# Will this change to a Trainium2 kernel pass its check?

The kernel runs 3 model parts in a row (lintf, moonenc, read2) on the 8 cores of one Trainium2 chip. It is written with Tile and Bass and kept as a source tree under src/, which a build step joins into one file. The check builds it, runs it in the instruction-level simulator with the race detector on, and compares the outputs with a reference. The source before the change passes.

## The change

~~~diff
--- a/src/common/arena.py
+++ b/src/common/arena.py
@@ -12,12 +12,12 @@
 TOTAL = 212832
 BANKS, PAIRED = 8, 4
 PSUM = {
-    "lintf.flip": (0, 1, 2, 3),
-    "lintf.sums": (5, 4, 7, 5),
-    "lintf.qkv": (4, 5), "lintf.heads": 7,
-    "lintf.rows": 6,
-    "lintf.scores": (0, 1, 2, 3),
-    "lintf.mix": (6, 4, 5),
+    "lintf.flip": (0, 1),
+    "lintf.sums": (5, 6, 7, 5),
+    "lintf.qkv": (2, 3), "lintf.heads": 5,
+    "lintf.rows": 4,
+    "lintf.scores": 6, "lintf.state": 7,
+    "lintf.mix": (0, 1, 0),
     "lintf.project": (0, 1), "lintf.norm2": (2, 3),
     "lintf.up": (0, 1, 2, 3, 4, 5, 6, 7), "lintf.down": (0, 1, 2, 3),
     "lintf.finish": (0, 1),
--- a/src/common/stream.py
+++ b/src/common/stream.py
@@ -1,17 +1,17 @@
 from src.common.core import whole
-RING = 10
+RING = 16
 class Stream:
     def __init__(self, k):
         self.k = k
         self.ring = [k.tc.alloc_semaphore(f"load{r}") for r in range(RING)]
-    def run(self, name, first, loads, pace=0, queues=1):
+    def run(self, name, first, loads, pace=0, queues=(0,)):
         k, done = self.k, {}
         with k.tc.tile_critical(name=name, done=done):
             if pace:
                 k.nc.sync.wait_ge(k.pace, pace)
             for n, (tensor, dst, src) in enumerate(loads):
                 slot, turn = (first + n) % RING, n // RING
-                queue = (k.nc.sync, k.nc.scalar)[n % queues]
+                queue = (k.nc.sync, k.nc.scalar)[queues[n % len(queues)]]
                 if turn:
                     queue.wait_ge(self.ring[slot], 16 * turn)
                 queue.dma_start(out=dst, in_=src).then_inc(self.ring[slot], 16)
--- a/src/lintf/attend.py
+++ b/src/lintf/attend.py
@@ -1,4 +1,5 @@
-from src.common import norms
+from src.common.arena import PSUM
+from src.common import warm
 from src.common.core import whole
 from src.lintf import fold, mix, norm1, qkv, scores
 from src.lintf.config import HEAD
@@ -11,121 +12,125 @@
         pool(k, t)
         finish(k, t, done)
         whole(done)
-def attend(k, t, i):
-    for n in scores.pieces(i):
-        scores.multiply(k, t, n)
 def tensor(k, t):
-    fold.columns(k, t, 0)
+    for which in range(2):
+        fold.columns(k, t, which)
+    warm.inline(k, PSUM["lintf.qkv"][1], 6)
+    fold.six(k, t)
     norm1.flip(k, t, 0)
-    fold.columns(k, t, 1)
+    fold.six_more(k, t)
     norm1.flip(k, t, 1)
-    fold.six(k, t)
+    qkv.project(k, t, 0)
+    norm1.turn(k, t, 0)
     norm1.flip(k, t, 2)
-    fold.six_more(k, t)
-    qkv.project(k, t, 0)
+    qkv.complete(k, t, 0)
+    qkv.project(k, t, 1)
+    norm1.turn(k, t, 1)
     norm1.flip(k, t, 3)
-    norm1.turn(k, t, 0)
-    qkv.project(k, t, 1)
-    qkv.complete(k, t, 0)
-    norm1.turn(k, t, 1)
+    qkv.complete(k, t, 1)
     norm1.flip(k, t, 4)
-    qkv.complete(k, t, 1)
-    norm1.flip(k, t, 5)
     for i in range(2, 6):
         qkv.project(k, t, i)
         norm1.turn(k, t, i)
         qkv.flip(k, t, i - 2)
-        if i >= 3:
-            attend(k, t, i - 3)
+        if i >= 4:
+            scores.multiply(k, t, i - 3)
         qkv.complete(k, t, i)
-    for i in range(3):
-        mix.weigh(k, t, i)
+        if i == 2:
+            norm1.flip(k, t, 5)
+        if i == 3:
+            scores.multiply(k, t, 0)
+        if i >= 4:
+            mix.weigh(k, t, i - 4)
     qkv.flip(k, t, 4)
-    for i in range(3, 5):
-        attend(k, t, i)
-        mix.weigh(k, t, i)
+    scores.multiply(k, t, 3)
+    mix.weigh(k, t, 2)
+    scores.multiply(k, t, 4)
+    qkv.flip(k, t, 5)
+    mix.weigh(k, t, 3)
     mix.flip(k, t, 0)
-    qkv.flip(k, t, 5)
-    attend(k, t, 5)
+    mix.weigh(k, t, 4)
+    scores.multiply(k, t, 5)
     mix.flip(k, t, 1)
     mix.weigh(k, t, 5)
     mix.flip(k, t, 2)
 def scalar(k, t):
-    norm1.evacuate(k, t, 0)
     fold.keep_bias(k, t)
     fold.weights(k, t, 0)
+    norm1.evacuate(k, t, 0)
+    fold.high_parts(k, t)
     norm1.evacuate(k, t, 1)
+    norm1.keep(k, t, 0)
     norm1.evacuate(k, t, 2)
-    fold.high_parts(k, t)
+    qkv.exp(k, t, 0)
+    norm1.keep(k, t, 1)
     norm1.evacuate(k, t, 3)
-    norm1.keep(k, t, 0)
-    norm1.keep(k, t, 1)
-    qkv.exp(k, t, 0)
+    qkv.exp(k, t, 1)
     norm1.evacuate(k, t, 4)
-    norm1.evacuate(k, t, 5)
-    qkv.exp(k, t, 1)
     for i in range(2, 6):
         norm1.keep(k, t, i)
         qkv.keep(k, t, i - 2)
-        if i == 5:
-            keep(k, t, 2, False)
         qkv.exp(k, t, i)
+        if i == 2:
+            norm1.evacuate(k, t, 5)
+        if i == 4:
+            scores.keep_state(k, t, 0)
     qkv.keep(k, t, 4)
-    keep(k, t, 3, False)
-    keep(k, t, 4, False)
-    mix.keep(k, t, 0)
+    scores.keep_state(k, t, 1)
     qkv.keep(k, t, 5)
-    keep(k, t, 5, False)
-    mix.keep(k, t, 1)
-    mix.keep(k, t, 2)
-def keep(k, t, i, masked):
-    for n in scores.pieces(i):
-        if scores.masked(n) == masked:
-            scores.keep(k, t, n)
+    for g in range(3):
+        mix.keep(k, t, g)
 def vector(k, t):
     fold.keep_gain(k, t)
+    fold.weights(k, t, 1)
+    fold.weights(k, t, 2)
     norm1.stats(k, t, 0)
-    fold.weights(k, t, 1)
     norm1.stats(k, t, 1)
+    fold.low_parts(k, t)
     norm1.stats(k, t, 2)
-    fold.low_parts(k, t)
     norm1.stats(k, t, 3)
     qkv.rows(k, t, 0)
     norm1.stats(k, t, 4)
     qkv.rows(k, t, 1)
     norm1.stats(k, t, 5)
     qkv.rows(k, t, 2)
+    qkv.rows(k, t, 3)
+    scores.keep(k, t, 0)
+    qkv.rows(k, t, 4)
+    scores.keep(k, t, 1)
+    scores.keep(k, t, 2)
+    qkv.rows(k, t, 5)
     for i in range(3, 6):
-        qkv.rows(k, t, i)
-        keep(k, t, i - 3, True)
-    for i in range(3, 6):
-        keep(k, t, i, True)
+        scores.keep(k, t, i)
         mix.divide(k, t, i - 3)
 def pool(k, t):
+    for h in range(2):
+        k.nc.gpsimd.memset(t.qT[HEAD - HEAD * h:2 * HEAD - HEAD * h, h, :], 0.0).then_inc(k.e0, 1)
+        k.nc.gpsimd.wait_ge(k.e0, h + 1)
     k.nc.gpsimd.memset(t.va[:, :, :, HEAD:], 1.0).then_inc(k.e0, 1)
-    fold.weights(k, t, 2)
     for i in range(6):
         norm1.parts(k, t, i)
 def finish(k, t, done):
     c, b, n = k.const, k.banks, k.norm
     done[(k.stat, 6)] = [n.st, n.mv, *t.x]
     done[(k.rsq, 30)] = [n.mv, n.root, n.power, n.shift, t.six]
-    done[(k.scaled, 6)] = [t.six, c.ident, b[6]]
-    done[(k.shift, 6)] = [t.rows, b[6]]
-    done[(k.flip, 9)] = [*t.x, c.ident, t.mix, *b[:4], b[4], b[5], b[6]]
-    done[(k.flip_a, 9)] = [t.xT, t.mixT, *b[:4], b[4], b[5], b[6]]
-    done[(k.e0, 2)] = [t.va, t.w[2], t.w_g, t.g_cols]
-    done[(k.e1, 3)] = [t.g_row, t.b_row, c.ones, *t.w, t.b6, t.sel, t.b_qkv, t.w_g, b[4], b[5], b[7]]
-    done[(k.e2, 3)] = [t.g_cols, t.w[1], t.w_g, t.high, t.low, t.pairs, b[5], b[7]]
-    done[(k.mm_a, 3)] = [t.b6, t.w[0], t.w_g, t.g_cols, t.high, b[4], b[7]]
-    done[(k.mm, 6)] = [t.xT, t.w_g, t.rows, t.pairs, b[4], b[5]]
-    done[(k.exp, 6)] = [t.e, t.one, n.shift, b[4], b[5]]
-    done[(k.top, 6)] = [t.qk, t.e, t.va, n.root, b[4], b[5]]
-    done[(k.val, 6)] = [t.qk, c.ident, b[7]]
-    done[(k.val_a, 6)] = [t.qkT, b[7]]
-    done[(k.score, len(scores.PIECES))] = [t.qkT, *b[:4]]
-    done[(k.score_a, scores.ready(5)[0])] = [t.sT, *b[:4]]
-    done[(k.score_d, scores.ready(5)[1])] = [t.sT, c.mask, *b[:4]]
-    done[(k.pv, 3)] = [t.sT, t.va, b[4], b[5], b[6]]
-    done[(k.pv_d, 3)] = [t.mix, n.st, b[4], b[5], b[6]]
+    done[(k.scaled, 6)] = [t.six, c.ident, b[4]]
+    done[(k.shift, 6)] = [t.rows, b[4]]
+    done[(k.flip, 9)] = [*t.x, c.ident, t.mix, b[0], b[1]]
+    done[(k.flip_a, 9)] = [t.xT, t.mixT, b[0], b[1]]
+    done[(k.e0, 3)] = [t.va, t.qT]
+    done[(k.e1, 3)] = [t.g_row, t.b_row, c.ones, *t.w, t.b6, t.sel, t.b_qkv, t.w_g, b[5], b[6], b[7]]
+    done[(k.e2, 4)] = [t.g_cols, *t.w[1:], t.w_g, t.high, t.low, t.pairs, b[5], b[7]]
+    done[(k.mm_a, 3)] = [t.b6, t.w[0], t.w_g, t.g_cols, t.high, b[6], b[7]]
+    done[(k.mm, 6)] = [t.xT, t.w_g, t.rows, t.pairs, b[2], b[3]]
+    done[(k.exp, 6)] = [t.e, t.one, n.shift, b[2], b[3]]
+    done[(k.top, 6)] = [t.qk, t.e, t.va, n.root, b[2], b[3]]
+    done[(k.val, 6)] = [t.qk, c.ident, b[5]]
+    done[(k.val_a, 6)] = [t.qT, t.kT, b[5]]
+    done[(k.score, 6)] = [t.qT, t.kT, b[6], b[7]]
+    done[(k.e3, 4)] = [t.qk, t.va, b[7]]
+    done[(k.pv_a, 2)] = [t.state, b[7]]
+    done[(k.score_d, 6)] = [t.sT, c.mask, b[6]]
+    done[(k.pv, 3)] = [t.sT, t.va, t.qT, t.state, b[0], b[1]]
+    done[(k.pv_d, 3)] = [t.mix, n.st, b[0], b[1]]
 
--- a/src/lintf/fold.py
+++ b/src/lintf/fold.py
@@ -19,21 +19,20 @@
 def keep_gain(k, t):
     k.nc.vector.wait_ge(k.e1, 1)
     k.nc.vector.tensor_copy(t.g_cols[:], k.banks[GAIN][:, :KT]).then_inc(k.e2, 1)
+    k.nc.vector.drain()
 def keep_bias(k, t):
     k.nc.scalar.wait_ge(k.e1, 2)
     src = k.banks[BIAS][:, :KT].unsqueeze(2).to_broadcast([128, KT, 3])
     k.nc.scalar.copy(t.b6[:, :, 3:], src).then_inc(k.mm_a, 1)
 def weights(k, t, j):
-    engine, event = ((k.nc.scalar, k.mm_a), (k.nc.vector, k.e2), (k.nc.gpsimd, k.e0))[j]
-    if j != 1:
-        engine.wait_ge(k.e2, 1)
     if j:
         gain = t.g_cols[:].unsqueeze(2).to_broadcast([128, KT, 128])
-        engine.tensor_tensor(t.w_g[:, :, j, :], t.w[j][:], gain, op=Alu.mult).then_inc(event, 1)
+        k.nc.vector.tensor_tensor(t.w_g[:, :, j, :], t.w[j][:], gain, op=Alu.mult).then_inc(k.e2, 1)
         return
+    k.nc.scalar.wait_ge(k.e2, 1)
     for n in range(KT):
-        put = flips.gain_out(engine, t.w_g[:, n, j, :], t.w[j][:, n, :], t.g_cols[:, n:n + 1])
-    put.then_inc(event, 1)
+        put = flips.gain_out(k.nc.scalar, t.w_g[:, n, j, :], t.w[j][:, n, :], t.g_cols[:, n:n + 1])
+    put.then_inc(k.mm_a, 1)
 def six(k, t):
     k.nc.tensor.wait_ge(k.mm_a, 1)
     out = k.banks[SIX][:6, :384]
@@ -43,7 +42,7 @@
         if j < 2:
             k.nc.tensor.matmul(out[:, 128 * j:128 * j + 128], t.sel[:1, 6:], k.const.ones[:1, :], start=False, stop=False)
 def six_more(k, t):
-    for event, count in ((k.mm_a, 2), (k.e2, 2), (k.e0, 2)):
+    for event, count in ((k.mm_a, 2), (k.e2, 3)):
         k.nc.tensor.wait_ge(event, count)
     out = k.banks[SIX][:6, :384]
     k.nc.tensor.matmul(out, t.sel[:1, 6:], t.b_qkv[:], start=False, stop=False)
--- a/src/lintf/mix.py
+++ b/src/lintf/mix.py
@@ -1,20 +1,24 @@
 from src.common.arena import PSUM
 from src.common import softmax
-from src.lintf import scores
+from src.common.products import product
 from src.lintf.config import DIV_EPS, HEAD
 BANKS = PSUM["lintf.mix"]
 GROUPS = ((0, 1, 2), (3, 4), (5,))
 FLIPS = 6
 def weigh(k, t, i):
     nc, g = k.nc, next(g for g, tiles in enumerate(GROUPS) if i in tiles)
-    for event, n in zip((k.score_a, k.score_d), scores.ready(i)):
-        if n:
-            nc.tensor.wait_ge(event, n)
+    nc.tensor.wait_ge(k.score_d, i + 1)
+    if i == 0:
+        nc.tensor.wait_ge(k.flip_a, FLIPS)
+    if i >= 2:
+        nc.tensor.wait_ge(k.pv_a, i // 2)
+    if i == GROUPS[2][0]:
+        nc.tensor.wait_ge(k.flip_a, FLIPS + 1)
     for h in range(2):
         at = ((i - GROUPS[g][0]) * 2 + h) * 65
-        for j in range(i + 1):
-            col = scores.at(i, h, j)
-            put = nc.tensor.matmul(k.banks[BANKS[g]][:, at:at + 65], t.sT[:, col:col + 128], t.va[:, j, h, :], start=j == 0, stop=j == i)
+        steps = [(t.sT[:, i, h, 128 * n:128 * n + 128], t.va[:, j, h, :]) for n, j in enumerate(range(i - i % 2, i + 1))]
+        steps += [(t.qT[:, h, 128 * i:128 * i + 128], t.state[:, p, :]) for p in range(i // 2)]
+        put = product(k, k.banks[BANKS[g]][:, at:at + 65], steps)
     if i == GROUPS[g][-1]:
         put.then_inc(k.pv, 1)
 def divide(k, t, g):
--- a/src/lintf/norm1.py
+++ b/src/lintf/norm1.py
@@ -4,12 +4,12 @@
 from src.lintf.config import EPS, KT
 ROWS = PSUM["lintf.rows"]
 def flip(k, t, i):
-    if i >= 4:
-        k.nc.tensor.wait_ge(k.flip_a, i - 3)
-    flips.flip(k, PSUM["lintf.flip"][i % 4], [t.x[i][:, n::KT] for n in range(KT)], 128).then_inc(k.flip, 1)
+    if i >= 2:
+        k.nc.tensor.wait_ge(k.flip_a, i - 1)
+    flips.flip(k, PSUM["lintf.flip"][i % 2], [t.x[i][:, n::KT] for n in range(KT)], 128).then_inc(k.flip, 1)
 def evacuate(k, t, i):
     k.nc.scalar.wait_ge(k.flip, i + 1)
-    src = k.half(PSUM["lintf.flip"][i % 4]).rearrange("p (n t) -> p n t", n=KT)
+    src = k.half(PSUM["lintf.flip"][i % 2]).rearrange("p (n t) -> p n t", n=KT)
     flips.copy_out(k.nc.scalar, t.xT[:, :, 128 * i:128 * i + 128], src).then_inc(k.flip_a, 1)
 def stats(k, t, i):
     for c in range(2):
--- a/src/lintf/plan.py
+++ b/src/lintf/plan.py
@@ -13,8 +13,9 @@
         ("sel", "table", 34016, (128, 12), BF), ("low", "table", 34048, (6, 1), F32), ("one", "table", 34080, (128, 1), F32),
         ("e", "table", 39936, (128, 3, 256), F32),
         ("w_g", "table", 43008, (128, 8, 3, 128), BF),
-        ("qk", "table", 49152, (128, 2, 256), BF),
-        ("g_row", "table", 50176, (1, 1024), BF), ("b_row", "table", 52224, (1, 1024), BF), ("b_qkv", "table", 54272, (1, 384), BF),
+        ("qk", "table", 49152, (128, 3, 256), BF),
+        ("g_row", "table", 36864, (1, 1024), BF), ("b_row", "table", 50688, (1, 1024), BF), ("b_qkv", "table", 52736, (1, 384), BF),
+        ("state", "table", 53504, (128, 2, 65), BF),
         ("g_cols", "const", 1440, (128, 8), F32),
         ("w_o", "flip", 0, (128, 8, 1024), BF),
         ("w_up", "flip", 16384, (128, 8, 512), BF),
@@ -22,9 +23,10 @@
         ("w_dn", "flip", 24576, (128, 4, 1024), BF),
         *((f"h2A{c}", "flip", 32768 + 3072 * c, (128, 8, 2, 96), BF) for c in range(4)),
         ("hidT", "flip", 45056, (128, 4, 6, 128), BF),
-        ("qkT", "flip", 51200, (128, 2, 768), BF),
+        ("kT", "flip", 51200, (128, 768), BF),
         ("part", "flip", 0, (96, 8, 1024), BF),
-        ("sT", "live", 0, (128, 5376), BF),
+        ("sT", "live", 0, (128, 6, 2, 256), BF),
+        ("qT", "live", 6144, (128, 2, 768), BF),
         *((f"yp{i}", "live", 2048 * i, (128, 1024), BF) for i in range(6)),
         ("va", "live", 12288, (128, 6, 2, 65), BF),
         ("mix", "live", 13856, (128, 6, 128), BF),
@@ -47,7 +49,8 @@
     x = [(t.x[i], t.x[i][:], ins["lintf_x"][128 * i:128 * i + 128, :]) for i in range(6)]
     w = [(t.w[j], t.w[j][:], ins["lintf_w_" + n].rearrange("(p k) n -> p k n", p=128)) for j, n in enumerate("qkv")]
     own = [(t.b_qkv, t.b_qkv[:, 128 * j:128 * j + 128], ins["lintf_b_" + n].rearrange("(o n) -> o n", o=1)) for j, n in enumerate("qkv")]
-    return rows + x[:2] + w + own + x[2:]
+    return [*rows, w[0], w[1], w[2], x[1], x[0], *own, *x[2:]]
+FIRST_QUEUES = (0, 1, 0, 1, 0, 1) + 8 * (0,)
 def later_loads(t, ins):
     loads = []
     for w, n, order, parts in ((t.w_o, "w_o", "(k p)", 4), (t.w_up, "w_mup", "(p k)", 2), (t.w_dn, "w_mdown", "(k p)", 2)):
--- a/src/lintf/qkv.py
+++ b/src/lintf/qkv.py
@@ -12,7 +12,7 @@
                            start=n == 0, stop=False)
 def complete(k, t, i):
     if i == 0:
-        k.nc.tensor.wait_ge(k.e2, 3)
+        k.nc.tensor.wait_ge(k.e2, 4)
     k.nc.tensor.wait_ge(k.shift, i + 1)
     k.nc.tensor.matmul(k.banks[BANKS[i % 2]][:, :384], t.rows[:, i, :], t.pairs[:], start=False, stop=True).then_inc(k.mm, 1)
 def exp(k, t, i):
@@ -24,17 +24,21 @@
 def rows(k, t, i):
     nc, ps, root = k.nc, k.banks[BANKS[i % 2]], k.norm.root[:, i:i + 1]
     nc.vector.wait_ge(k.exp, i + 1)
-    if i >= 2:
-        nc.vector.wait_ge(k.val, i - 1)
-    nc.vector.scalar_tensor_tensor(t.qk[:, i % 2, :], ps[:, :256], root, t.e[:, i % 3, :], op0=Alu.mult, op1=Alu.max)
+    if i >= 3:
+        nc.vector.wait_ge(k.val, i - 2)
+        nc.vector.wait_ge(k.e3, i - 2)
+    nc.vector.scalar_tensor_tensor(t.qk[:, i % 3, :], ps[:, :256], root, t.e[:, i % 3, :], op0=Alu.mult, op1=Alu.max)
     src = ps[:, 256:384].rearrange("p (h e) -> p h e", h=2)
     nc.vector.tensor_scalar(t.va[:, i, :, :HEAD], src, root, None, op0=Alu.mult).then_inc(k.top, 1)
 def flip(k, t, i):
     k.nc.tensor.wait_ge(k.top, i + 1)
     k.nc.tensor.wait_ge(k.val_a, i)
-    flips.flip(k, HEADS, [t.qk[:, i % 2, 128 * j:128 * j + 128] for j in range(2)], 128).then_inc(k.val, 1)
+    flips.flip(k, HEADS, [t.qk[:, i % 3, 128 * j:128 * j + 128] for j in range(2)], 128).then_inc(k.val, 1)
 def keep(k, t, i):
+    tile = slice(128 * i, 128 * i + 128)
     k.nc.scalar.wait_ge(k.val, i + 1)
-    src = k.half(HEADS)[:, :256].rearrange("p (j t) -> p j t", j=2)
-    flips.copy_out(k.nc.scalar, t.qkT[:, :, 128 * i:128 * i + 128], src).then_inc(k.val_a, 1)
+    for h in range(2):
+        rows = slice(HEAD * h, HEAD * h + HEAD)
+        k.nc.scalar.copy(t.qT[rows, h, tile], k.half(HEADS)[rows, :128])
+    k.nc.scalar.copy(t.kT[:, tile], k.half(HEADS)[:, 128:256]).then_inc(k.val_a, 1)
 
--- a/src/lintf/scores.py
+++ b/src/lintf/scores.py
@@ -1,38 +1,38 @@
 from src.common.arena import PSUM
 from src.common.core import Alu
-BANKS = PSUM["lintf.scores"]
-PIECES = [(i, h, *span) for i in range(6) for span in ([(0, i - 1)] if i >= 2 else []) + [(max(i - 1, 0), i + 1)] for h in range(2)]
-def masked(n):
-    i, _, _, last = PIECES[n]
-    return last == i + 1
-def count(n):
-    return sum(masked(m) == masked(n) for m in range(n + 1))
-def at(i, h, j):
-    return 128 * (i * (i + 1) + h * (i + 1) + j)
-def pieces(i):
-    return [n for n, piece in enumerate(PIECES) if piece[0] == i]
-def multiply(k, t, n):
-    nc, (i, h, first, last) = k.nc, PIECES[n]
+from src.lintf.config import HEAD
+BANK, STATE = PSUM["lintf.scores"], PSUM["lintf.state"]
+PAIRS = 2
+def multiply(k, t, i):
+    nc, odd = k.nc, i % 2
     nc.tensor.wait_ge(k.val_a, i + 1)
-    if n == 0:
-        nc.tensor.wait_ge(k.flip_a, 6)
-    if n >= 4:
-        nc.tensor.wait_ge((k.score_a, k.score_d)[masked(n - 4)], count(n - 4))
-    rows = slice(64 * h, 64 * h + 64)
-    for j in range(first, last):
-        put = nc.tensor.matmul(k.banks[BANKS[n % 4]][:, 128 * (j - first):128 * (j - first) + 128], t.qkT[rows, 1, 128 * j:128 * j + 128],
-                               t.qkT[rows, 0, 128 * i:128 * i + 128], start=True, stop=True)
+    if i == 0:
+        nc.tensor.wait_ge(k.e0, 3)
+    nc.tensor.wait_ge(k.score_d, i)
+    for h in range(2):
+        for n, j in enumerate(range(i - odd, i + 1)):
+            at = 128 * ((1 + odd) * h + n)
+            put = nc.tensor.matmul(k.banks[BANK][:, at:at + 128], t.kT[:, 128 * j:128 * j + 128], t.qT[:, h, 128 * i:128 * i + 128],
+                                   start=True, stop=True)
     put.then_inc(k.score, 1)
-def keep(k, t, n):
-    nc, (i, h, first, last) = k.nc, PIECES[n]
-    width = 128 * (last - first)
-    dst, src = t.sT[:, at(i, h, first):at(i, h, first) + width], k.banks[BANKS[n % 4]][:, :width]
-    if masked(n):
-        nc.vector.wait_ge(k.score, n + 1)
-        nc.vector.tensor_tensor(dst, src, k.const.mask[:, 256 - width:], op=Alu.mult).then_inc(k.score_d, 1)
-    else:
-        nc.scalar.wait_ge(k.score, n + 1)
-        nc.scalar.copy(dst, src).then_inc(k.score_a, 1)
-def ready(i):
-    return tuple(sum(masked(n) == m and PIECES[n][0] <= i for n in range(len(PIECES))) for m in range(2))
+    if i < 2 * PAIRS:
+        for h in range(2):
+            add(k, t, i, h)
+def add(k, t, i, h):
+    if i == 2:
+        k.nc.tensor.wait_ge(k.pv_a, 1)
+    rows = slice(HEAD * h, HEAD * h + HEAD)
+    put = k.nc.tensor.matmul(k.banks[STATE][rows, :HEAD + 1], t.qk[:, i % 3, 128 + HEAD * h:128 + HEAD * h + HEAD], t.va[:, i, h, :],
+                             start=i % 2 == 0, stop=i % 2 == 1)
+    if h == 1:
+        put.then_inc(k.e3, 1)
+def keep_state(k, t, p):
+    k.nc.scalar.wait_ge(k.e3, 2 * p + 2)
+    k.nc.scalar.copy(t.state[:, p, :], k.banks[STATE][:, :HEAD + 1]).then_inc(k.pv_a, 1)
+def keep(k, t, i):
+    width = 128 * (1 + i % 2)
+    k.nc.vector.wait_ge(k.score, i + 1)
+    src = k.banks[BANK][:, :2 * width].rearrange("p (h t) -> p h t", h=2)
+    mask = k.const.mask[:, 256 - width:].unsqueeze(1).to_broadcast([128, 2, width])
+    k.nc.vector.tensor_tensor(t.sT[:, i, :, :width], src, mask, op=Alu.mult).then_inc(k.score_d, 1)
 
--- a/src/schedule.py
+++ b/src/schedule.py
@@ -17,12 +17,12 @@
 def program(k, lt, mt, rt, ins, outs):
     weights = stream.Stream(k)
     tables = read2_plan.table_loads(rt, ins)
-    n = weights.run("load_first", 0, lintf_plan.first_loads(lt, ins), queues=2)
-    pid = k.nc.sync.partition_id()
+    n = weights.run("load_first", 0, lintf_plan.first_loads(lt, ins), queues=lintf_plan.FIRST_QUEUES)
     norms.prepare(k)
     constants.prepare(k)
     fold.selectors(k, lt)
     n = weights.run("load_lintf", n, lintf_plan.later_loads(lt, ins) + moonenc_plan.qkvo_loads(mt, ins, 0))
+    pid = k.nc.sync.partition_id()
     small = lintf_plan.own_loads(lt, ins, pid) + constants.late_loads(k.const, ins) + moonenc_plan.angle_loads(mt, ins, pid)
     n = weights.run("load_small", n, small)
     lintf.attend_and_share(k, lt)
~~~

## Review

The change moves PSUM banks, SBUF offsets, semaphore counts and load queues. This look asks which tiles src/lintf/plan.py places in each region before the change, and at which offsets.

~~~text
$ cat -n src/lintf/plan.py | sed -n '1,80p'
1	import concourse.bass as bass
2	from src.common.core import BF, F32
3	def place(k):
4	    t = k.arena.place_all("lintf", [
5	        *((f"x{i}", "table", 2048 * i, (128, 1024), BF) for i in range(6)),
6	        ("xT", "table", 12288, (128, 8, 768), BF),
7	        *((f"w_{n}", "table", 24576 + 2048 * j, (128, 8, 128), BF) for j, n in enumerate("qkv")),
8	        ("high", "table", 30720, (6, 384), BF),
9	        ("pairs", "table", 31488, (6, 384), BF),
10	        ("rows", "table", 32256, (6, 6, 128), BF),
11	        ("six", "table", 33792, (128, 6, 6), BF),
12	        ("b6", "table", 33888, (128, 8, 6), BF),
13	        ("sel", "table", 34016, (128, 12), BF), ("low", "table", 34048, (6, 1), F32), ("one", "table", 34080, (128, 1), F32),
14	        ("e", "table", 39936, (128, 3, 256), F32),
15	        ("w_g", "table", 43008, (128, 8, 3, 128), BF),
16	        ("qk", "table", 49152, (128, 2, 256), BF),
17	        ("g_row", "table", 50176, (1, 1024), BF), ("b_row", "table", 52224, (1, 1024), BF), ("b_qkv", "table", 54272, (1, 384), BF),
18	        ("g_cols", "const", 1440, (128, 8), F32),
19	        ("w_o", "flip", 0, (128, 8, 1024), BF),
20	        ("w_up", "flip", 16384, (128, 8, 512), BF),
21	        ("b_up", "flip", 54272, (128, 4), F32),
22	        ("w_dn", "flip", 24576, (128, 4, 1024), BF),
23	        *((f"h2A{c}", "flip", 32768 + 3072 * c, (128, 8, 2, 96), BF) for c in range(4)),
24	        ("hidT", "flip", 45056, (128, 4, 6, 128), BF),
25	        ("qkT", "flip", 51200, (128, 2, 768), BF),
26	        ("part", "flip", 0, (96, 8, 1024), BF),
27	        ("sT", "live", 0, (128, 5376), BF),
28	        *((f"yp{i}", "live", 2048 * i, (128, 1024), BF) for i in range(6)),
29	        ("va", "live", 12288, (128, 6, 2, 65), BF),
30	        ("mix", "live", 13856, (128, 6, 128), BF),
31	        ("mixT", "mail", 0, (128, 8, 6, 16), BF),
32	        ("mixA", "mail", 1856, (128, 8, 96), BF),
33	        ("res", "live", 13856, (96, 1024), F32),
34	        *((f"h2T{c}", "mail", 384 * c, (128, 2, 96), BF) for c in range(4)),
35	        ("xr", "live", 21152, (96, 1024), BF),
36	        ("h2", "live", 19616, (96, 1024), BF),
37	        *((f"y0_{c}", "flip", 16384 + 1024 * c, (96, 512), BF) for c in range(2)),
38	    ])
39	    t.x = [getattr(t, f"x{i}") for i in range(6)]
40	    t.w = [t.w_q, t.w_k, t.w_v]
41	    t.y0 = [t.y0_0, t.y0_1]
42	    t.h2A, t.h2T = [t.h2A0, t.h2A1, t.h2A2, t.h2A3], [t.h2T0, t.h2T1, t.h2T2, t.h2T3]
43	    t.yp = [getattr(t, f"yp{i}") for i in range(6)]
44	    return t
45	def first_loads(t, ins):
46	    rows = [(t.g_row, t.g_row[:], ins["lintf_g_a"].rearrange("(o n) -> o n", o=1)), (t.b_row, t.b_row[:], ins["lintf_b_a"].rearrange("(o n) -> o n", o=1))]
47	    x = [(t.x[i], t.x[i][:], ins["lintf_x"][128 * i:128 * i + 128, :]) for i in range(6)]
48	    w = [(t.w[j], t.w[j][:], ins["lintf_w_" + n].rearrange("(p k) n -> p k n", p=128)) for j, n in enumerate("qkv")]
49	    own = [(t.b_qkv, t.b_qkv[:, 128 * j:128 * j + 128], ins["lintf_b_" + n].rearrange("(o n) -> o n", o=1)) for j, n in enumerate("qkv")]
50	    return rows + x[:2] + w + own + x[2:]
51	def later_loads(t, ins):
52	    loads = []
53	    for w, n, order, parts in ((t.w_o, "w_o", "(k p)", 4), (t.w_up, "w_mup", "(p k)", 2), (t.w_dn, "w_mdown", "(k p)", 2)):
54	        src = ins["lintf_" + n].rearrange(f"{order} n -> p k n", p=128)
55	        step = src.shape[1] // parts
56	        loads += [(w, w[:, c * step:(c + 1) * step, :], src[:, c * step:(c + 1) * step, :]) for c in range(parts)]
57	    return loads
58	def own_loads(t, ins, pid):
59	    return [(t.xr, t.xr[16 * i:16 * i + 16, :], ins["lintf_x"][bass.ds(pid * 16 + 128 * i, 16), :]) for i in range(6)]
~~~

The plan puts x, xT, weights, e, w_g and qk in the table region, with a gap between 34084 and 39936; the new g_row takes 36864. This look asks how src/common/arena.py sizes the regions and what it checks when it places a tile.

~~~text
$ cat -n src/common/arena.py | sed -n '1,80p'
1	from concourse import mybir
2	BF, F32 = mybir.dt.bfloat16, mybir.dt.float32
3	SIZE = {BF: 2, F32: 4}
4	REGIONS = {
5	    "const": (0, 6400),
6	    "mail": (6400, 3392),
7	    "moon": (9792, 66560),
8	    "table": (76352, 55296),
9	    "flip": (131648, 55296),
10	    "live": (186944, 25888),
11	}
12	TOTAL = 212832
13	BANKS, PAIRED = 8, 4
14	PSUM = {
15	    "lintf.flip": (0, 1, 2, 3),
16	    "lintf.sums": (5, 4, 7, 5),
17	    "lintf.qkv": (4, 5), "lintf.heads": 7,
18	    "lintf.rows": 6,
19	    "lintf.scores": (0, 1, 2, 3),
20	    "lintf.mix": (6, 4, 5),
21	    "lintf.project": (0, 1), "lintf.norm2": (2, 3),
22	    "lintf.up": (0, 1, 2, 3, 4, 5, 6, 7), "lintf.down": (0, 1, 2, 3),
23	    "lintf.finish": (0, 1),
24	    "moon.norm": (7, 5), "moon.k_q": (0, 2), "moon.v": (4, 5), "moon.heads": (3, 6),
25	    "moon.scores": (0, 1),
26	    "moon.rows": 4, "moon.by_token": 5, "moon.weights": (5, 6, 7),
27	    "moon.values": (0, 2), "moon.mix": (1, 3),
28	    "moon.project": 0, "moon.up": (1, 2, 3), "moon.down": 4,
29	    "read.enter": 0, "read.gate": 0, "read.roots": (1, 5), "read.hid": 2, "read.down": (3, 4),
30	    "read.logits": (0, 1, 2, 3), "read.flip": (4, 5), "read.out": (6, 7), "read.merge": (0, 4),
31	    "table": (0, 1, 2, 3),
32	    "idle": 6,
33	}
34	class Arena:
35	    def __init__(self, nc):
36	        self.nc, self.base, self.placed = nc, -(-nc.sbuf_base // 32) * 32, {}
37	        self.slab = nc.sbuf_tensor("slab", [128, TOTAL // 4], F32)
38	        self.slab.__enter__()
39	    def close(self):
40	        self.slab.__exit__(None, None, None)
41	    def place(self, name, region, at, shape, dtype):
42	        first, size = REGIONS[region]
43	        need = SIZE[dtype]
44	        for n in shape[1:]:
45	            need *= n
46	        assert at % 32 == 0 and at + need <= size, f"{name}: {at} + {need} bytes in {region} ({size})"
47	        assert name not in self.placed, name
48	        self.placed[name] = self.nc.alloc_sbuf_tensor_at(name, list(shape), dtype, offset=self.base + first + at)
49	        return self.placed[name]
50	    def place_all(self, prefix, rows):
51	        out = type(prefix, (), {})()
52	        for name, region, at, shape, dtype in rows:
53	            setattr(out, name, self.place(f"{prefix}_{name}", region, at, shape, dtype))
54	        return out
~~~

This look asks how src/lintf/fold.py builds selectors, gains, six and pairs, on which engines, waits and banks.

~~~text
$ cat -n src/lintf/fold.py | sed -n '1,80p'
1	from src.common.arena import PSUM
2	from src.common import constants, flips
3	from src.common.core import Alu
4	from src.common.products import product
5	from src.lintf.config import KT
6	GAIN, BIAS, SIX, MLP = PSUM["lintf.sums"]
7	def selectors(k, t):
8	    nc = k.nc
9	    for first, last, value in ((0, 3, -1.0), (3, 9, 0.0), (9, 12, 1.0)):
10	        nc.gpsimd.memset(t.sel[:, first:last], value)
11	    nc.gpsimd.memset(t.b6[:, :, :3], 0.0)
12	    nc.gpsimd.memset(t.one[:], 1.0)
13	    nc.vector.scalar_tensor_tensor(t.low[:], k.const.ident[:6, 2:3], -1.0, k.const.ident[:6, 5:6], op0=Alu.mult, op1=Alu.subtract)
14	def columns(k, t, which):
15	    row, bank = (t.g_row, t.b_row)[which], k.banks[(GAIN, BIAS)[which]]
16	    for n in range(KT):
17	        put = k.nc.tensor.matmul(bank[:, n:n + 1], row[:1, n::KT], k.const.ones[:1, :1], start=True, stop=True)
18	    put.then_inc(k.e1, 1)
19	def keep_gain(k, t):
20	    k.nc.vector.wait_ge(k.e1, 1)
21	    k.nc.vector.tensor_copy(t.g_cols[:], k.banks[GAIN][:, :KT]).then_inc(k.e2, 1)
22	def keep_bias(k, t):
23	    k.nc.scalar.wait_ge(k.e1, 2)
24	    src = k.banks[BIAS][:, :KT].unsqueeze(2).to_broadcast([128, KT, 3])
25	    k.nc.scalar.copy(t.b6[:, :, 3:], src).then_inc(k.mm_a, 1)
26	def weights(k, t, j):
27	    engine, event = ((k.nc.scalar, k.mm_a), (k.nc.vector, k.e2), (k.nc.gpsimd, k.e0))[j]
28	    if j != 1:
29	        engine.wait_ge(k.e2, 1)
30	    if j:
31	        gain = t.g_cols[:].unsqueeze(2).to_broadcast([128, KT, 128])
32	        engine.tensor_tensor(t.w_g[:, :, j, :], t.w[j][:], gain, op=Alu.mult).then_inc(event, 1)
33	        return
34	    for n in range(KT):
35	        put = flips.gain_out(engine, t.w_g[:, n, j, :], t.w[j][:, n, :], t.g_cols[:, n:n + 1])
36	    put.then_inc(event, 1)
37	def six(k, t):
38	    k.nc.tensor.wait_ge(k.mm_a, 1)
39	    out = k.banks[SIX][:6, :384]
40	    for j in range(3):
41	        for n in range(KT):
42	            k.nc.tensor.matmul(out[:, 128 * j:128 * j + 128], t.b6[:, n, :], t.w[j][:, n, :], start=j + n == 0, stop=False)
43	        if j < 2:
44	            k.nc.tensor.matmul(out[:, 128 * j:128 * j + 128], t.sel[:1, 6:], k.const.ones[:1, :], start=False, stop=False)
45	def six_more(k, t):
46	    for event, count in ((k.mm_a, 2), (k.e2, 2), (k.e0, 2)):
47	        k.nc.tensor.wait_ge(event, count)
48	    out = k.banks[SIX][:6, :384]
49	    k.nc.tensor.matmul(out, t.sel[:1, 6:], t.b_qkv[:], start=False, stop=False)
50	    for n in range(KT):
51	        put = k.nc.tensor.matmul(out, t.sel[:, :6], t.w_g[:, n].rearrange("p j c -> p (j c)"), start=False, stop=n == KT - 1)
52	    put.then_inc(k.e1, 1)
53	def high_parts(k, t):
54	    k.nc.scalar.wait_ge(k.e1, 3)
55	    k.nc.scalar.copy(t.high[:], k.banks[SIX][:6, :384]).then_inc(k.mm_a, 1)
56	def low_parts(k, t):
57	    k.nc.vector.wait_ge(k.mm_a, 3)
58	    k.nc.vector.scalar_tensor_tensor(t.pairs[:], t.high[:], t.low[:], k.banks[SIX][:6, :384], op0=Alu.mult, op1=Alu.add).then_inc(k.e2, 1)
59	def up(k, t):
60	    nc, c = k.nc, k.const
61	    gain = constants.column(k, "lintf_g_m")
62	    for m in range(4):
63	        steps = [(t.w_up[:, n, 128 * m:128 * m + 128], c.late[:, 8 + n:9 + n]) for n in range(KT)]
64	        put = product(k, k.banks[MLP][:, m:m + 1], steps)
65	    put.then_inc(k.e1, 1)
66	    nc.vector.wait_ge(k.e1, 1)
67	    nc.vector.tensor_tensor(t.b_up[:], k.banks[MLP][:, 0:4], constants.column(k, "lintf_b_mup"), op=Alu.add).then_inc(k.e2, 1)
68	    nc.scalar.wait_ge(k.e1, 1)
69	    for n in range(KT):
70	        flips.gain_out(nc.scalar, t.w_up[:, n, :], t.w_up[:, n, :], gain[:, n:n + 1]).then_inc(k.e0, 1)
71	def up_uses(k, t, done):
72	    c = k.const
73	    done[(k.e0, KT)] = [t.w_up, c.late_f]
74	    done[(k.e1, 1)] = [t.w_up, c.late, k.banks[MLP]]
75	    done[(k.e2, 1)] = [t.b_up, c.cols, k.banks[MLP]]
~~~

This look asks how src/lintf/norm1.py orders flip, evacuate, stats, parts, turn and keep by semaphore.

~~~text
$ cat -n src/lintf/norm1.py | sed -n '1,70p'
1	from src.common.arena import PSUM
2	from src.common import flips, norms
3	from src.common.core import Alu
4	from src.lintf.config import EPS, KT
5	ROWS = PSUM["lintf.rows"]
6	def flip(k, t, i):
7	    if i >= 4:
8	        k.nc.tensor.wait_ge(k.flip_a, i - 3)
9	    flips.flip(k, PSUM["lintf.flip"][i % 4], [t.x[i][:, n::KT] for n in range(KT)], 128).then_inc(k.flip, 1)
10	def evacuate(k, t, i):
11	    k.nc.scalar.wait_ge(k.flip, i + 1)
12	    src = k.half(PSUM["lintf.flip"][i % 4]).rearrange("p (n t) -> p n t", n=KT)
13	    flips.copy_out(k.nc.scalar, t.xT[:, :, 128 * i:128 * i + 128], src).then_inc(k.flip_a, 1)
14	def stats(k, t, i):
15	    for c in range(2):
16	        norms.piece(k, i, c, t.x[i][:, 512 * c:512 * c + 512], 128)
17	    k.nc.vector.drain()
18	    k.nc.vector.bn_aggr(k.norm.mv[:, i, :], k.norm.st[:, i, :, :]).then_inc(k.stat, 1)
19	def parts(k, t, i):
20	    pool, n, steps = k.nc.gpsimd, k.norm, 5 * i
21	    root, var = n.root[:, i:i + 1], n.mv[:, i, 1:2]
22	    pool.wait_ge(k.stat, i + 1)
23	    pool.tensor_scalar(root, var, EPS, None, op0=Alu.add).then_inc(k.rsq, 1)
24	    pool.wait_ge(k.rsq, steps + 1)
25	    pool.tensor_tensor(root, root, n.power[:], op=Alu.pow).then_inc(k.rsq, 1)
26	    pool.wait_ge(k.rsq, steps + 2)
27	    pool.tensor_scalar(n.shift[:, i:i + 1], root, -1.0, None, op0=Alu.mult)
28	    pool.tensor_scalar(var, var, EPS, root, op0=Alu.add, op1=Alu.mult).then_inc(k.rsq, 1)
29	    pool.wait_ge(k.rsq, steps + 3)
30	    six = t.six[:, i, :].rearrange("p (m c) -> p m c", m=2)
31	    pool.tensor_copy(six[:, :, 0::2], n.mv[:, i, :].unsqueeze(2).to_broadcast([128, 2, 2])).then_inc(k.rsq, 1)
32	    pool.wait_ge(k.rsq, steps + 4)
33	    pool.tensor_tensor(six[:, :, 1], n.mv[:, i, :], six[:, :, 0], op=Alu.subtract).then_inc(k.rsq, 1)
34	def turn(k, t, i):
35	    k.nc.tensor.wait_ge(k.rsq, 5 * i + 5)
36	    k.nc.tensor.wait_ge(k.shift, i)
37	    k.nc.tensor.transpose(k.half(ROWS)[:6, 128 * i:128 * i + 128], t.six[:, i, :], k.const.ident[:]).then_inc(k.scaled, 1)
38	def keep(k, t, i):
39	    k.nc.scalar.wait_ge(k.scaled, i + 1)
40	    k.nc.scalar.copy(t.rows[:, i, :], k.half(ROWS)[:6, 128 * i:128 * i + 128]).then_inc(k.shift, 1)
~~~

This look asks how src/lintf/qkv.py orders project, complete, exp, rows, flip and keep, which the change edits.

~~~text
$ cat -n src/lintf/qkv.py | sed -n '1,60p'
1	from src.common.arena import PSUM
2	from src.common import flips
3	from src.common.core import Act, Alu
4	from src.lintf.config import HEAD, KT
5	BANKS, HEADS = PSUM["lintf.qkv"], PSUM["lintf.heads"]
6	def project(k, t, i):
7	    k.nc.tensor.wait_ge(k.flip_a, i + 1)
8	    if i >= 2:
9	        k.nc.tensor.wait_ge(k.top, i - 1)
10	    for n in range(KT):
11	        k.nc.tensor.matmul(k.banks[BANKS[i % 2]][:, :384], t.xT[:, n, 128 * i:128 * i + 128], t.w_g[:, n].rearrange("p j c -> p (j c)"),
12	                           start=n == 0, stop=False)
13	def complete(k, t, i):
14	    if i == 0:
15	        k.nc.tensor.wait_ge(k.e2, 3)
16	    k.nc.tensor.wait_ge(k.shift, i + 1)
17	    k.nc.tensor.matmul(k.banks[BANKS[i % 2]][:, :384], t.rows[:, i, :], t.pairs[:], start=False, stop=True).then_inc(k.mm, 1)
18	def exp(k, t, i):
19	    e = t.e[:, i % 3, :]
20	    k.nc.scalar.wait_ge(k.mm, i + 1)
21	    k.nc.scalar.activation(e, k.banks[BANKS[i % 2]][:, :256], Act.Relu, bias=t.one[:], scale=k.norm.shift[:, i:i + 1])
22	    k.nc.scalar.drain()
23	    k.nc.scalar.activation(e, e, Act.Exp, scale=-1.0).then_inc(k.exp, 1)
24	def rows(k, t, i):
25	    nc, ps, root = k.nc, k.banks[BANKS[i % 2]], k.norm.root[:, i:i + 1]
26	    nc.vector.wait_ge(k.exp, i + 1)
27	    if i >= 2:
28	        nc.vector.wait_ge(k.val, i - 1)
29	    nc.vector.scalar_tensor_tensor(t.qk[:, i % 2, :], ps[:, :256], root, t.e[:, i % 3, :], op0=Alu.mult, op1=Alu.max)
30	    src = ps[:, 256:384].rearrange("p (h e) -> p h e", h=2)
31	    nc.vector.tensor_scalar(t.va[:, i, :, :HEAD], src, root, None, op0=Alu.mult).then_inc(k.top, 1)
32	def flip(k, t, i):
33	    k.nc.tensor.wait_ge(k.top, i + 1)
34	    k.nc.tensor.wait_ge(k.val_a, i)
35	    flips.flip(k, HEADS, [t.qk[:, i % 2, 128 * j:128 * j + 128] for j in range(2)], 128).then_inc(k.val, 1)
36	def keep(k, t, i):
37	    k.nc.scalar.wait_ge(k.val, i + 1)
38	    src = k.half(HEADS)[:, :256].rearrange("p (j t) -> p j t", j=2)
39	    flips.copy_out(k.nc.scalar, t.qkT[:, :, 128 * i:128 * i + 128], src).then_inc(k.val_a, 1)
~~~

This look asks how src/lintf/mix.py orders weigh, divide, flip and keep, and which banks and counts they use.

~~~text
$ cat -n src/lintf/mix.py | sed -n '1,60p'
1	from src.common.arena import PSUM
2	from src.common import softmax
3	from src.lintf import scores
4	from src.lintf.config import DIV_EPS, HEAD
5	BANKS = PSUM["lintf.mix"]
6	GROUPS = ((0, 1, 2), (3, 4), (5,))
7	FLIPS = 6
8	def weigh(k, t, i):
9	    nc, g = k.nc, next(g for g, tiles in enumerate(GROUPS) if i in tiles)
10	    for event, n in zip((k.score_a, k.score_d), scores.ready(i)):
11	        if n:
12	            nc.tensor.wait_ge(event, n)
13	    for h in range(2):
14	        at = ((i - GROUPS[g][0]) * 2 + h) * 65
15	        for j in range(i + 1):
16	            col = scores.at(i, h, j)
17	            put = nc.tensor.matmul(k.banks[BANKS[g]][:, at:at + 65], t.sT[:, col:col + 128], t.va[:, j, h, :], start=j == 0, stop=j == i)
18	    if i == GROUPS[g][-1]:
19	        put.then_inc(k.pv, 1)
20	def divide(k, t, g):
21	    nc, first, count = k.nc, GROUPS[g][0], len(GROUPS[g])
22	    ps = k.banks[BANKS[g]][:, :130 * count].rearrange("p (i h e) -> p i h e", i=count, h=2)
23	    den = k.norm.st[:, g, 0, :2 * count].rearrange("p (i h) -> p i h", i=count)
24	    nc.vector.wait_ge(k.pv, g + 1)
25	    nc.vector.tensor_scalar_add(den, ps[:, :, :, HEAD], DIV_EPS)
26	    nc.vector.drain()
27	    mix = t.mix[:, first:first + count, :].rearrange("p i (h e) -> p i h e", h=2)
28	    softmax.divided(k, mix, ps[:, :, :, :HEAD], den, den, [128, count, 2, HEAD]).then_inc(k.pv_d, 1)
29	def flip(k, t, g):
30	    nc, bank = k.nc, k.half(BANKS[g])
31	    nc.tensor.wait_ge(k.pv_d, g + 1)
32	    for n, i in enumerate(GROUPS[g]):
33	        put = nc.tensor.transpose(bank[:, n * 128:n * 128 + 128], t.mix[:, i, :], k.const.ident[:])
34	    put.then_inc(k.flip, 1)
35	def keep(k, t, g):
36	    first, count = GROUPS[g][0], len(GROUPS[g])
37	    k.nc.scalar.wait_ge(k.flip, FLIPS + g + 1)
38	    src = k.half(BANKS[g])[:, :128 * count].rearrange("p (i s a) -> p i s a", i=count, s=8)
39	    dst = t.mixT[:, :, first:first + count, :].rearrange("p s i a -> p i s a")
40	    k.nc.scalar.copy(dst, src).then_inc(k.flip_a, 1)
~~~

This look asks which semaphores src/common/core.py allocates, how many there are and what whole does with done.

~~~text
$ cat -n src/common/core.py | sed -n '1,80p'
1	from concourse import mybir
2	from src.common import arena
3	BF, F32 = mybir.dt.bfloat16, mybir.dt.float32
4	Act, Alu, AX = mybir.ActivationFunctionType, mybir.AluOpType, mybir.AxisListType
5	EVENTS = (
6	    "stat", "rsq", "shift", "scaled",
7	    "flip", "flip_a", "flip_d",
8	    "mm", "mm_a", "mm_d",
9	    "low", "exp", "top",
10	    "val", "val_a",
11	    "score", "score_a", "score_d",
12	    "pv", "pv_d", "pv_a",
13	    "e0", "e1", "e2", "e3",
14	)
15	class Core:
16	    def __init__(self, tc):
17	        self.tc, self.nc = tc, tc.nc
18	        nc = self.nc
19	        self.arena = arena.Arena(nc)
20	        self.pairs = [nc.alloc_psum_tensor(f"pair{b}", [128, 1024], F32) for b in range(arena.PAIRED // 2)]
21	        single = [nc.alloc_psum_tensor(f"bank{b}", [128, 512], F32) for b in range(arena.PAIRED, arena.BANKS)]
22	        self.banks = [pair[:, 512 * h:512 * h + 512] for pair in self.pairs for h in range(2)] + [one[:] for one in single]
23	        for name in EVENTS:
24	            setattr(self, name, tc.alloc_semaphore(name))
25	        self.pace = tc.alloc_semaphore("pace")
26	    def half(self, b):
27	        return self.banks[b].bitcast(BF)
28	    def close(self):
29	        self.arena.close()
30	def whole(done):
31	    for event, tensors in done.items():
32	        handles = {str(one.name): one for one in (getattr(t, "tensor", t) for t in tensors)}
33	        done[event] = [one[:] for one in handles.values()]
34	def touch(engine, *tensors):
35	    engine.clobber_nop([engine.lower_ap(getattr(t, "tensor", t)[:]) for t in tensors])
~~~

The core listing shows 25 event semaphores plus pace, and whole turns each done list into full tiles. Hazards to close: table and live bytes for g_row, state and qT; bank 7 start flags by row halves; tile counts e0, e2, e3, pv_a. This look asks what the docs say about start flags, accumulation and zeroing of a PSUM bank.

~~~text
$ grep -rnE 'start=|zero region|pending|accumulat' docs
(library or docs, not printed)
~~~

The docs pointed to memories/02-psum.md line 13 and engines/06-advanced-details.md line 154: on TRN2 a start resets the has_written bits, and leaves the data, over the bank in the 32-partition quadrants written, so the two state halves in bank 7 likely do not disturb each other. The state matmul of h equal to 1 writes 64 rows at partition 64, so this look asks what the docs say about PE row and column tiles running at once.

~~~text
$ grep -rnE '[Cc]ol(umn)? tile|[Rr]ow tile|tile_position|PE tile|column group' docs/trainium-docs
(library or docs, not printed)
~~~

The docs grep pointed to engines/01-tensor-engine.md lines 385 to 433 on tiles of the PE array. This look asks whether two column tiles can finish out of order, because in the new scores.add only the matmul of h equal to 1 increments e3.

~~~text
$ cat -n docs/trainium-docs/engines/01-tensor-engine.md | sed -n '385,440p'
(library or docs, not printed)
~~~

The open question for the run is whether bf16 state rounding and six further ring semaphores are accepted.

## Verdict

1. The change moves PSUM banks, serialises scores in bank 6, sums two token pairs into state in bank 7, splits qkT into qT and kT, and enlarges the load ring.
2. Bytes: in plan.py g_row ends at 38912 before e at 39936; qk ends at 50688, b_row 52736, b_qkv 53504, state 53764. sT ends at 6144, qT at 9216. No overlap in attention.
3. Banks: flips wait flip_a i-1; weigh(0) waits flip_a 6, weigh(5) waits 7. Bank 5 goes from GAIN (e2) to heads (val_a); bank 6 from BIAS (mm_a) to scores (score_d); bank 7 from SIX (e2 4) to state (pv_a 1 before add(2)).
4. State halves occupy different quadrants, so the psum page keeps their start flags apart; by the traces reported in 01-tensor-engine.md matmuls end in issue order, so e3 on the second half covers both.
5. qk: rows(i) waits val and e3 at i-2, covering flip(i-3) and add(i-3). The zero halves of qT wait on e0 3.
6. Engine orders: multiply(1) needs keep(0) behind rows(3), fed by earlier add(0); weigh(4) needs keep_state(1), fed by add(3). No cycle was found.
7. Counts: e0 3, e2 4, e3 4, pv_a 2, score_d 6 match done.
8. Open, weighed small: the semaphore limit for six more slots, and the tolerance for bf16 state. Likely passes.

Forecast: passes.

## The check

~~~text
tile_stack_lintf_moonenc_read2.py: 46 modules, 2021 lines
Relative error of output 0 in the simulator: 2.978e-03
Relative error of output 1 in the simulator: 3.472e-03
Relative error of output 2 in the simulator: 1.013e-02
1 passed
~~~

## What the pass rests on

The run passed with relative errors 2.978e-03, 3.472e-03 and 1.013e-02, which answers both open points: neither the ring's semaphores nor the bf16 state was refused. The question now is whether the e3 wait in qkv.rows alone keeps rows(3) from overwriting qk[0] before scores.add(0) reads it.

The wait on e3 in qkv.rows guards the reuse of qk as a ring of three. rows(3) on vector overwrites qk[0], which scores.add(0) on tensor reads for the state. Its other waits, exp at 4 and val at 1, are met by qkv.exp(3), behind complete(3), and by flip(0); complete(3) and flip(0) are both issued before multiply(0) and its add(0). Without e3 nothing orders that read before the overwrite, so the race detector should report vector's write of qk against the matmul's read. For rows(4) and rows(5), complete(4) and complete(5) follow add(1) and add(2), so exp covers them.

~~~diff
--- a/src/lintf/qkv.py
+++ b/src/lintf/qkv.py
@@ -26,7 +26,6 @@
     nc.vector.wait_ge(k.exp, i + 1)
     if i >= 3:
         nc.vector.wait_ge(k.val, i - 2)
-        nc.vector.wait_ge(k.e3, i - 2)
     nc.vector.scalar_tensor_tensor(t.qk[:, i % 3, :], ps[:, :256], root, t.e[:, i % 3, :], op0=Alu.mult, op1=Alu.max)
     src = ps[:, 256:384].rearrange("p (h e) -> p h e", h=2)
     nc.vector.tensor_scalar(t.va[:, i, :, :HEAD], src, root, None, op0=Alu.mult).then_inc(k.top, 1)
~~~

Data race: the build should succeed and the race detector should raise RaceCondition on lintf_qk, between the vector write of rows(3) and the tensor read of scores.add(0), before any output is compared.

~~~text
tile_stack_lintf_moonenc_read2.py: 46 modules, 2020 lines
E   concourse.bass_interp.WorkerRaceCondition: Worker process crashed during simulation: 1 (exit code 1), 2 (exit code 1), 3 (exit code 1), 4 (exit code 1), 5 (exit code 1), 6 (exit code 1), 7 (exit code 1), 8 (exit code 1)
E   Worker 1 raised bass_rust.RaceCondition: Single-core race (core 0)
E   WRITE(timed_kernel/lintf_qk_128) without proper synchronization with prior op READ(timed_kernel/lintf_qk_128) which is PE instruction #152, but this WRITE is only synchronized with PE instructions through #149.
E   Prior Instruction I-601 :  PE Matmult out=[dt.float32@bank7_set:[[512, 64], [1, 65]]] in=[dt.bfloat16@timed_kernel/lintf_va_153_set:[[780, 128], [1, 65]], dt.bfloat16@timed_kernel/lintf_qk_128_set+128:[[768, 128], [1, 64]]] start_tensor_calc=True stop_tensor_calc=False tile_size=(128, 64) tile_position=(0, 0)  layer=timed_kernel
E   Current Instruction I-871 : DVE TensorScalarPtr wait:S[val]>=1 out=[dt.bfloat16@timed_kernel/lintf_qk_128_set:[[768, 128], [1, 256]]] in=[dt.float32@pair1_set+512:[[1024, 128], [1, 256]], dt.float32@timed_kernel/norm_root_105_set+3:[[6, 128], [1, 1]], dt.float32@timed_kernel/lintf_e_126_set:[[768, 128], [1, 256]]] op0=AluOpType.mult reverse0=False op1=AluOpType.max reverse1=False apply_transpose=False is_tensor_scalar_addr=False is_scalar_tensor_tensor=True is_tensor_tensor_scan=False negate_second_output=False  layer=timed_kernel
E   Prior READ AP: PhysicalAccessPattern(ap=[[768, 128], [1, 64]], offset=128, dtype=dt.bfloat16, dynamic_ap_info=None, memref='timed_kernel/lintf_qk_128', memsetref='timed_kernel/lintf_qk_128_set', shape_register=None, bass_ap=None)
E   Current WRITE AP: PhysicalAccessPattern(ap=[[768, 128], [1, 256]], offset=0, dtype=dt.bfloat16, dynamic_ap_info=None, memref='timed_kernel/lintf_qk_128', memsetref='timed_kernel/lintf_qk_128_set', shape_register=None, bass_ap=None)
E   Shadow view of prior READ:382
E   Shadow view of current WRITE:283
E   Prior Instruction Traceback:
E     File "test_sim_stack_lintf_moonenc_read2.py", line 1161, in test_tile_stack_lintf_moonenc_read2
E       _rtest()
E     File "test_sim_stack_lintf_moonenc_read2.py", line 867, in test_tile_stack_lintf_moonenc_read2
E       _ret = tile_stack_lintf_moonenc_read2_kernel(tc, ins, outs)
E     File "src/main.py:13, in tile_stack_lintf_moonenc_read2_kernel
E       schedule__run(tc, ins, outs)
E     File "src/schedule.py:15, in schedule__run
E       schedule__program(k, lt, mt, rt, ins, outs)
E     File "src/schedule.py:28, in schedule__program
E       lintf_layer__attend_and_share(k, lt)
E     File "src/lintf/layer.py:7, in lintf_layer__attend_and_share
E       lintf_attend__run(k, t)
E     File "src/lintf/attend.py:9, in lintf_attend__run
E       lintf_attend__tensor(k, t)
E     File "src/lintf/attend.py:42, in lintf_attend__tensor
E       lintf_scores__multiply(k, t, 0)
E     File "src/lintf/scores.py:20, in lintf_scores__multiply
E       lintf_scores__add(k, t, i, h)
E     File "src/lintf/scores.py:25, in lintf_scores__add
E       put = k.nc.tensor.matmul(k.banks[lintf_scores__STATE][rows, :lintf_config__HEAD + 1], t.qk[:, i % 3, 128 + lintf_config__HEAD * h:128 + lintf_config__HEAD * h + lintf_config__HEAD], t.va[:, i, h, :],
E   Current Instruction Traceback:
E     File "test_sim_stack_lintf_moonenc_read2.py", line 1161, in test_tile_stack_lintf_moonenc_read2
E       _rtest()
E     File "test_sim_stack_lintf_moonenc_read2.py", line 867, in test_tile_stack_lintf_moonenc_read2
E       _ret = tile_stack_lintf_moonenc_read2_kernel(tc, ins, outs)
E     File "src/main.py:13, in tile_stack_lintf_moonenc_read2_kernel
E       schedule__run(tc, ins, outs)
E     File "src/schedule.py:15, in schedule__run
E       schedule__program(k, lt, mt, rt, ins, outs)
E     File "src/schedule.py:28, in schedule__program
...
E     File "src/lintf/qkv.py:29, in lintf_qkv__rows
E       nc.vector.scalar_tensor_tensor(t.qk[:, i % 3, :], ps[:, :256], root, t.e[:, i % 3, :], op0=common_core__Alu.mult, op1=common_core__Alu.max)
E   caused by RuntimeError: in instruction I-871: OpDebugInfo(OpDebugInfoData { op_name: None, tensorizer_id: None, filename: Some("tile_stack_lintf_moonenc_read2.py"), lineno: Some(550), bass_funcname: Some("lintf_qkv__rows"), kernel_name: Some("test_tile_stack_lintf_moonenc_read2:timed_kernel"), 
E   (The other workers' errors are in this exception's `raised`, and on stderr.)
1 failed
~~~

## Why

In the changed src/lintf/qkv.py, rows(3) on the vector engine overwrites slot 0 of qk. Two tensor-engine steps read that slot: qkv.flip(0), counted by val, and the new scores.add(0), counted by e3. The changed kernel passed. With only the e3 wait removed, all 8 workers crashed, and worker 1's RaceCondition set the DVE write of lintf_qk, which still waited for val at 1, against add(0)'s matmul, PE instruction 152, while the write was synchronized only through 149. The runs do not isolate the moved banks, SBUF offsets, pv_a waits or load ring.

In both versions that passed, rows waited, before reusing a qk slot, on val for flip's read, and in the changed one also on e3 for add's; the run with val but no e3 failed.

Read before the verdict: src/lintf/plan.py:1-80, src/common/arena.py:1-80, src/lintf/fold.py:1-80, src/lintf/norm1.py:1-70, src/lintf/qkv.py:1-60, src/lintf/mix.py:1-60, src/common/core.py:1-80, docs/trainium-docs/engines/01-tensor-engine.md:385-440.
